# Will this change to a Trainium2 kernel pass its check?

The kernel runs 3 model parts in a row (bitnet, griffin, tinyllama) on the 8 cores of one Trainium2 chip. It is written with Tile and Bass and kept as a source tree under src/, which a build step joins into one file. The check builds it, runs it in the instruction-level simulator with the race detector on, and compares the outputs with a reference. The source before the change passes.

## The change

~~~diff
--- a/src/bitnet/inputs.py
+++ b/src/bitnet/inputs.py
@@ -23,6 +23,8 @@
 def turn(k):
     nc, a = k.nc, k.arena
     x, ident = a["b_xtok"], a["c_ident"]
+    nc.gpsimd.memset(a["b_ss"][:], 1.0)
+    squares(k, (0, 1))
     for i0 in range(0, KC, 3):
         n = min(3, KC - i0)
         ps = a.bank("tp", (128, 3, TOKENS), BF16)
@@ -33,16 +35,15 @@
                 )
         for i in range(n):
             dst, g = a["b_xT"][:, i0 + i, :], k.rows.col("b_ga", i0 + i)
-            if i == 1 and i0 > 6:
+            if (i0 + i) % 2:
                 nc.scalar.activation(dst, ps[:, i, :], ACT.Copy, scale=g)
             else:
                 nc.vector.tensor_scalar_mul(dst, ps[:, i, :], g)
-def squares(k):
+def squares(k, tiles):
     nc, a = k.nc, k.arena
-    ss = a["b_ss"]
-    nc.gpsimd.memset(ss[:], 1.0)
-    for t, (_, n) in enumerate(TILES):
-        nc.scalar.activation(a["b_junk"][:n], a["b_xtok"][:n, t, :], ACT.Square, accum_out=ss[:n, t : t + 1])
+    for t in tiles:
+        n = TILES[t][1]
+        nc.scalar.activation(a["b_junk"][:n], a["b_xtok"][:n, t, :], ACT.Square, accum_out=a["b_ss"][:n, t : t + 1])
 def scale(k):
     spread(k, k.arena["b_rb"][:], rstd(k, k.arena["b_ss"][:], D, EPS), TILES)
 def residual(k):
--- a/src/bitnet/mlp.py
+++ b/src/bitnet/mlp.py
@@ -52,7 +52,8 @@
         for m in range(4):
             banks.append(Sums(k, 1 if m == 3 else 2, n))
             k.marks[f"b_gate{c}"] = feed(m, order[:HALF])
-        r3 = scales(k, c, sums)
+            if m == 1:
+                r3 = scales(k, c, sums)
         feed(0, order[HALF:])
         spread(k, a[f"b_r3{c}"][:], r3, [(0, own), (own, own)])
     def group(m):
--- a/src/bitnet/plan.py
+++ b/src/bitnet/plan.py
@@ -34,8 +34,8 @@
         Buf("b_xrr", (128, OWNS), BF16, B_QKV, B_WO),
         Buf("b_wgu", (128, KC, 2, FFC), BF16, B_QKV, B_MLP),
         Buf("b_wgur", (128, KC, 2, 64), BF16, B_WO, B_MLP),
-        Buf("b_wd", (128, 3, D), BF16, B_MLP, B_DOWN),
-        Buf("b_wdr", (128, D), BF16, B_MLP, B_DOWN),
+        Buf("b_wd", (128, 3, D), BF16, B_WO, B_DOWN),
+        Buf("b_wdr", (128, D), BF16, B_WO, B_DOWN),
         Buf("b_gated", (128, 2, 2, CHUNKS[0][1]), F32, B_MLP, B_MLP),
     ]
     for c, (_, n) in enumerate(CHUNKS):
--- a/src/bitnet/proj.py
+++ b/src/bitnet/proj.py
@@ -27,7 +27,8 @@
     feed = lambda j, heads: sums[j].feed(0, [(outs[j][1](i), moving(k, c, landed, i, outs[j][2])) for i in heads])
     for heads in ARRIVALS[:2]:
         for j in range(3):
-            feed(j, heads)
+            last = feed(j, heads)
+    k.marks.setdefault("b_proj", last)
     for m in range(2):
         feed(m, ARRIVALS[2])
         nc.vector.tensor_add(x1[:, m, :], sums[m].ps[:], a["b_xr"][:, m, t0 : t0 + n])
--- a/src/bitnet/rotary.py
+++ b/src/bitnet/rotary.py
@@ -1,6 +1,7 @@
 from concourse import bass
 from src.bitnet.config import CHUNKS, OWN, SCALE, TILES, TOKENS
 from src.common.cores import BF16
+from src.common.mm import chain
 def tables(k):
     nc, a = k.nc, k.arena
     cs = a["b_cs"]
@@ -31,6 +32,7 @@
     t1, t2 = (a["b_turn"][:, k.turns % 2, i, :n] for i in range(2))
     nc.vector.tensor_mul(t1, ps, a["b_cosT"][:, row, :n])
     nc.vector.tensor_mul(t2, ps, a["b_sinT"][:, row, :n])
-    nc.vector.tensor_add(dst[0:64, :], t1[0:64, :], t2[64:128, :])
-    nc.vector.tensor_add(dst[64:128, :], t1[64:128, :], t2[0:64, :])
+    out = a.bank("acc", (128, n))
+    chain(nc, out[:], [(a["c_ident"][:], t1), (a["c_swap"][:], t2)])
+    nc.scalar.copy(dst, out[:])
 
--- a/src/common/consts.py
+++ b/src/common/consts.py
@@ -7,6 +7,7 @@
     return [
         Buf("c_ident", (128, 128), BF16, *ALWAYS),
         Buf("c_ones", (128, 128), BF16, *ALWAYS),
+        Buf("c_swap", (128, 128), BF16, *ALWAYS),
         Buf("c_ones8", (8, 1), F32, *ALWAYS),
         Buf("c_half", (8, 2), F32, *ALWAYS),
     ]
@@ -17,6 +18,8 @@
     nc.gpsimd.affine_select(
         ident[:], ones[:], pattern=[[-1, 128]], compare_op=ALU.is_equal, fill=0.0, base=0, channel_multiplier=1
     )
+    for h in range(2):
+        nc.gpsimd.tensor_copy(a["c_swap"][:, 64 * h : 64 * h + 64], ident[:, 64 - 64 * h : 128 - 64 * h])
     nc.vector.memset(a["c_ones8"][:], 1.0)
     for h in range(2):
         nc.vector.tensor_reduce(out=a["c_half"][:, h : h + 1], in_=ident[:8, h:8:2], op=ALU.add, axis=k.X)
--- a/src/griffin/gates.py
+++ b/src/griffin/gates.py
@@ -28,7 +28,6 @@
         for j, (name, bias) in enumerate((("g_tr", 2), ("g_ti", 4))):
             b = h[:, bias + m : bias + m + 1]
             nc.scalar.activation(a[name][:, m, :], banks[m][j], ACT.Tanh, bias=b, scale=0.5)
-    for m in range(2):
         s, keep = h[:, m : m + 1], a["g_tr"][:, m, :]
         nc.scalar.activation(keep, keep, ACT.Exp, bias=s, scale=s)
     for m in range(2):
--- a/src/griffin/inputs.py
+++ b/src/griffin/inputs.py
@@ -16,7 +16,8 @@
         for m in range(2):
             banks[j, m] = Sums(k, 1, TOKENS)
             feed(j, m, ORDER[:HALF])
-    scale = Rstd(k, rows, D, EPS)
+        if j == 0:
+            scale = Rstd(k, rows, D, EPS)
     feed(0, 0, ORDER[HALF:])
     scale.spread(rs[:])
     nc.gpsimd.memset(a["g_u"][:, :, : TAPS - 1], 0.0)
--- a/src/griffin/mlp.py
+++ b/src/griffin/mlp.py
@@ -20,7 +20,8 @@
         return last
     for m in range(GROUPS):
         feed(m, ORDER[:HALF])
-    scale = Rstd(k, rows, D, EPS)
+        if m == 1:
+            scale = Rstd(k, rows, D, EPS)
     for m in range(GROUPS):
         k.marks[f"g_gate{m}"] = feed(m, ORDER[HALF:])
         if m == 0:
--- a/src/schedule.py
+++ b/src/schedule.py
@@ -51,7 +51,6 @@
             tinyllama_in = griffin(k, griffin_in)
             tinyllama(k, *tinyllama_in)
 def bitnet_attention(k):
-    b_inputs.squares(k)
     k.rows.turn(k, first=True)
     b_inputs.turn(k)
     b_att.masks(k)
@@ -79,6 +78,9 @@
     for c in range(2):
         b_proj.project(k, c, mixes)
         x1.append(b_proj.hand_out(k, c))
+        if c == 0:
+            k.stream.hold(k.marks["b_proj"])
+            b_mlp.load_down(k)
     g_gates.constants(k)
     k.arena.enter(stages.B_MLP)
     for c in range(2):
@@ -97,7 +99,7 @@
     return x
 def load_griffin(k):
     k.stream.hold(k.marks["b_gate0"])
-    for load in (b_mlp.load_down, g_in.load, g_gates.load, g_proj.load, g_mlp.load):
+    for load in (g_in.load, g_gates.load, g_proj.load, g_mlp.load):
         load(k)
 def griffin(k, x):
     u = g_in.branches(k, *x)
~~~

## Review

The change moves b_wd and b_wdr to an earlier stage, adds c_swap, uses an acc bank in rotary and reorders statistics. Which files does src hold?

~~~text
$ wc -l src/*
    1 src/NAME
   98 src/bitnet/attention.py
   19 src/bitnet/config.py
   60 src/bitnet/inputs.py
   91 src/bitnet/mlp.py
   13 src/bitnet/output.py
   68 src/bitnet/plan.py
   50 src/bitnet/proj.py
   52 src/bitnet/qkv.py
   35 src/bitnet/rotary.py
  206 src/build.py
   58 src/common/arena.py
   22 src/common/consts.py
   11 src/common/cores.py
   70 src/common/exchange.py
   19 src/common/landing.py
   13 src/common/layout.py
   35 src/common/mm.py
   56 src/common/norms.py
   30 src/common/outputs.py
   54 src/common/rows.py
   13 src/common/rsqrt.py
    1 src/common/stages.py
   18 src/common/stream.py
   19 src/common/sums.py
   11 src/common/weave.py
    9 src/griffin/config.py
   47 src/griffin/gates.py
   15 src/griffin/handover.py
   45 src/griffin/inputs.py
   47 src/griffin/mlp.py
    5 src/griffin/output.py
   51 src/griffin/plan.py
   25 src/griffin/proj.py
   34 src/main.py
  136 src/schedule.py
  104 src/tinyllama/attention.py
   27 src/tinyllama/cache.py
   12 src/tinyllama/config.py
   26 src/tinyllama/output.py
   44 src/tinyllama/plan.py
   44 src/tinyllama/qkv.py
   33 src/tinyllama/rotary.py
 1827 total
~~~

The listing gave 43 files with 1827 lines in all: 41 kernel files, src/NAME and src/build.py. In what order do the first 80 lines of src/schedule.py enter stages and call the changed functions?

~~~text
$ cat -n src/schedule.py | sed -n '1,80p'
1	from concourse import mybir
2	from src.bitnet import attention as b_att
3	from src.bitnet import inputs as b_inputs
4	from src.bitnet import mlp as b_mlp
5	from src.bitnet import output as b_out
6	from src.bitnet import plan as b_plan
7	from src.bitnet import proj as b_proj
8	from src.bitnet import qkv as b_qkv
9	from src.bitnet import rotary as b_rot
10	from src.bitnet.config import SHARED
11	from src.common import consts, landing, norms, stages
12	from src.common.cores import Cores
13	from src.common.exchange import Exchange
14	from src.common.rows import Rows
15	from src.common.weave import weave
16	from src.griffin import gates as g_gates
17	from src.griffin import handover as g_hand
18	from src.griffin import inputs as g_in
19	from src.griffin import mlp as g_mlp
20	from src.griffin import output as g_out
21	from src.griffin import plan as g_plan
22	from src.griffin import proj as g_proj
23	from src.tinyllama import attention as t_att
24	from src.tinyllama import cache as t_cache
25	from src.tinyllama import output as t_out
26	from src.tinyllama import plan as t_plan
27	from src.tinyllama import qkv as t_qkv
28	from src.tinyllama import rotary as t_rot
29	ENGINE = mybir.EngineType
30	ORDERED = {ENGINE.PE, ENGINE.Activation, ENGINE.DVE, ENGINE.Pool, ENGINE.SP}
31	def buffers(rows):
32	    own = consts.buffers() + rows.buffers() + landing.buffers() + norms.buffers()
33	    return own + b_plan.buffers() + g_plan.buffers() + t_plan.buffers()
34	def vectors():
35	    rows = Rows()
36	    for add in (b_plan.rows, g_plan.rows, t_plan.rows):
37	        add(rows)
38	    return rows
39	def run(k):
40	    with k.tc.manual_schedule(engines=ORDERED):
41	        k.rows.load_rows(k, first=True)
42	        b_inputs.load(k)
43	        b_inputs.load_tables(k)
44	        k.cores = Cores(k.nc)
45	        b_qkv.load(k)
46	        b_proj.load(k)
47	        consts.make(k)
48	        with Exchange(k, k.landing.aps() + b_plan.landings(k) + k.outputs.aps()) as k.exchange:
49	            mixes = bitnet_attention(k)
50	            griffin_in = bitnet_mlp(k, mixes)
51	            tinyllama_in = griffin(k, griffin_in)
52	            tinyllama(k, *tinyllama_in)
53	def bitnet_attention(k):
54	    b_inputs.squares(k)
55	    k.rows.turn(k, first=True)
56	    b_inputs.turn(k)
57	    b_att.masks(k)
58	    k.rows.load_rows(k)
59	    b_inputs.load_residual(k)
60	    kv = b_qkv.kv(k)
61	    b_inputs.scale(k)
62	    b_rot.tables(k)
63	    b_mlp.load(k)
64	    q0 = b_qkv.q(k, 0)
65	    b_qkv.trade(k, kv)
66	    b_rot.query_tables(k)
67	    b_qkv.turn_q(k, 0, q0)
68	    for head in (1, SHARED):
69	        b_qkv.turn_q(k, head, b_qkv.q(k, head))
70	    k.arena.enter(stages.B_ATT)
71	    mixes = b_att.attention(k)
72	    k.arena.enter(stages.B_WO)
73	    k.rows.turn(k)
74	    b_inputs.residual(k)
75	    return mixes
76	def bitnet_mlp(k, mixes):
77	    b_mlp.pair_up(k)
78	    x1, y = [], {}
79	    for c in range(2):
80	        b_proj.project(k, c, mixes)
~~~

Lines 1 to 80 of src/schedule.py were shown: run() uses manual_schedule for five engines, and squares stands first on lines 54 to 56. Bank sizes per tag are not yet shown. Which PSUM pools, with how many buffers, does src/main.py set up?

~~~text
$ cat -n src/main.py | sed -n '1,34p'
1	from contextlib import ExitStack
2	from types import SimpleNamespace
3	from concourse import mybir
4	from src.common.arena import Arena
5	from src.common.landing import Landing
6	from src.common.outputs import Outputs
7	from src.common.stream import Stream
8	from src.griffin.plan import VECTORS
9	from src.schedule import buffers, run, vectors
10	ALL = ("core_a", "core_b", "hbm")
11	PAIR = ("core_a", "core_b")
12	BANKS = {"acc": 5, "tp": 2, "misc": 1}
13	def input_shard_spec():
14	    columns = [f"griffin_w_{n}" for n in ("y", "u", "r", "i", "o", "mgate", "mup")]
15	    columns += ["bitnet_w_gate", "bitnet_w_up", "griffin_taps", "tinyllama_w_o"]
16	    rows = ["bitnet_w_down", "griffin_w_mdown"]
17	    by_pair = ["bitnet_w_q"] + [f"tinyllama_w_{n}" for n in "qkv"]
18	    vectors = [f"griffin_{n}" for n in VECTORS] + ["tinyllama_g_a"]
19	    caches = ("tinyllama_k_past", "tinyllama_v_past")
20	    return (
21	        dict.fromkeys(columns, (None, ALL))
22	        | dict.fromkeys(rows, (ALL, None))
23	        | dict.fromkeys(by_pair, (None, PAIR))
24	        | dict.fromkeys(vectors, (ALL,))
25	        | dict.fromkeys(caches, ("hbm", PAIR, None, None))
26	    )
27	def tile_stack_bitnet_griffin_tinyllama_kernel(tc, ins, outs):
28	    with ExitStack() as stack:
29	        sbuf = stack.enter_context(tc.sbuf_pool(name="arena", bufs=1))
30	        psum = {t: stack.enter_context(tc.psum_pool(name="banks_" + t, bufs=n)) for t, n in BANKS.items()}
31	        k = SimpleNamespace(tc=tc, nc=tc.nc, ins=ins, outs=outs, rows=vectors(), X=mybir.AxisListType.X, marks={})
32	        k.arena = Arena(sbuf, psum, buffers(k.rows))
33	        k.rows.k, k.stream, k.landing, k.outputs = k, Stream(k), Landing(k), Outputs(k, 2)
34	        run(k)
~~~

The stage order up to B_WO is known; the inputs file of the changed squares and turn has not been shown. Which writers and readers do b_ss, b_xtok and b_junk have in it?

~~~text
$ cat -n src/bitnet/inputs.py | sed -n '1,60p'
1	from concourse import bass
2	from src.bitnet.config import CHUNKS, D, EPS, KC, MAIN, OWN, OWNS, REM0, TILES, TOKENS
3	from src.common.cores import BF16
4	from src.common.layout import own_columns
5	from src.common.mm import ACT
6	from src.common.norms import rstd, spread
7	def load(k):
8	    for t, (t0, n) in enumerate(TILES):
9	        k.stream.load(k.arena["b_xtok"][:n, t, :], k.ins["bitnet_x"][t0 : t0 + n, :], packet=2 * D)
10	def load_tables(k):
11	    for at, name in ((0, "cos"), (2, "sin")):
12	        src, dst = k.ins["bitnet_" + name], k.arena["b_cs"]
13	        k.stream.load(dst[:, :2, at, :], src[:256, :].rearrange("(q t) e -> t q e", t=128))
14	        k.stream.load(dst[:64, 2, at, :], src[256:, :])
15	def load_residual(k):
16	    a, cores, x = k.arena, k.cores, k.ins["bitnet_x"]
17	    main = x[:, bass.ds(cores.rank * MAIN, MAIN)]
18	    for t, (t0, n) in enumerate(TILES):
19	        k.stream.small(a["b_xrtok"][:n, t, :], main[t0 : t0 + n, :])
20	    for c, ((t0, _), own) in enumerate(zip(CHUNKS, OWN)):
21	        rows, cols = bass.ds(cores.half * own + t0, own), bass.ds(cores.pair * 128 + REM0, 128)
22	        k.stream.small(a["b_xrrtok"][:own, c, :], x[rows, cols])
23	def turn(k):
24	    nc, a = k.nc, k.arena
25	    x, ident = a["b_xtok"], a["c_ident"]
26	    for i0 in range(0, KC, 3):
27	        n = min(3, KC - i0)
28	        ps = a.bank("tp", (128, 3, TOKENS), BF16)
29	        for i in range(n):
30	            for t, (t0, m) in enumerate(TILES):
31	                nc.tensor.transpose(
32	                    ps[:, i, t0 : t0 + m], x[:m, t, (i0 + i) * 128 : (i0 + i + 1) * 128], ident[:m, :m]
33	                )
34	        for i in range(n):
35	            dst, g = a["b_xT"][:, i0 + i, :], k.rows.col("b_ga", i0 + i)
36	            if i == 1 and i0 > 6:
37	                nc.scalar.activation(dst, ps[:, i, :], ACT.Copy, scale=g)
38	            else:
39	                nc.vector.tensor_scalar_mul(dst, ps[:, i, :], g)
40	def squares(k):
41	    nc, a = k.nc, k.arena
42	    ss = a["b_ss"]
43	    nc.gpsimd.memset(ss[:], 1.0)
44	    for t, (_, n) in enumerate(TILES):
45	        nc.scalar.activation(a["b_junk"][:n], a["b_xtok"][:n, t, :], ACT.Square, accum_out=ss[:n, t : t + 1])
46	def scale(k):
47	    spread(k, k.arena["b_rb"][:], rstd(k, k.arena["b_ss"][:], D, EPS), TILES)
48	def residual(k):
49	    nc, a = k.nc, k.arena
50	    ident = a["c_ident"]
51	    for m in range(2):
52	        ps = a.bank("tp", (128, TOKENS), BF16)
53	        for t, (t0, n) in enumerate(TILES):
54	            nc.tensor.transpose(ps[:, t0 : t0 + n], own_columns(a["b_xrtok"][:n, t, :], m), ident[:n, :n])
55	        nc.vector.tensor_copy(a["b_xr"][:, m, :], ps[:])
56	    ps = a.bank("tp", (128, OWNS), BF16)
57	    for c, own in enumerate(OWN):
58	        at = c * OWN[0]
59	        nc.tensor.transpose(ps[:, at : at + own], a["b_xrrtok"][:own, c, :], ident[:own, :own])
60	    nc.vector.tensor_copy(a["b_xrr"][:], ps[:])
~~~

Rotary gains a matmul chain into an acc bank. What is the whole of src/bitnet/rotary.py, and what sources do t1 and t2 have?

~~~text
$ cat -n src/bitnet/rotary.py | sed -n '1,35p'
1	from concourse import bass
2	from src.bitnet.config import CHUNKS, OWN, SCALE, TILES, TOKENS
3	from src.common.cores import BF16
4	def tables(k):
5	    nc, a = k.nc, k.arena
6	    cs = a["b_cs"]
7	    for q, n in ((slice(0, 2), 128), (slice(2, 3), 64)):
8	        nc.gpsimd.tensor_copy(cs[:n, q, 1, :], cs[:n, q, 0, :])
9	        nc.gpsimd.tensor_scalar_mul(cs[:n, q, 3, :], cs[:n, q, 2, :], -1.0)
10	    for i, name in enumerate(("b_cosT", "b_sinT")):
11	        ps = a.bank("tp", (128, TOKENS), BF16)
12	        for t, (t0, n) in enumerate(TILES):
13	            nc.tensor.transpose(
14	                ps[:, t0 : t0 + n],
15	                cs[:n, t, 2 * i : 2 * i + 2, :].rearrange("t h e -> t (h e)"),
16	                a["c_ident"][:n, :n],
17	            )
18	        nc.vector.tensor_mul(a[name][:, 0, :], a["b_rb"][:], ps[:])
19	def query_tables(k):
20	    a = k.arena
21	    for name in ("b_cosT", "b_sinT"):
22	        t = a[name]
23	        k.nc.gpsimd.tensor_scalar_mul(t[:, 1, :], t[:, 0, :], SCALE)
24	        for c, ((t0, _), own) in enumerate(zip(CHUNKS, OWN)):
25	            at = c * OWN[0]
26	            k.nc.vector.tensor_copy(t[:, 2, at : at + own], t[:, 1, bass.ds(k.cores.half * own + t0, own)])
27	def turn(k, dst, ps, row):
28	    nc, a = k.nc, k.arena
29	    n = dst.shape[-1]
30	    k.turns = getattr(k, "turns", -1) + 1
31	    t1, t2 = (a["b_turn"][:, k.turns % 2, i, :n] for i in range(2))
32	    nc.vector.tensor_mul(t1, ps, a["b_cosT"][:, row, :n])
33	    nc.vector.tensor_mul(t2, ps, a["b_sinT"][:, row, :n])
34	    nc.vector.tensor_add(dst[0:64, :], t1[0:64, :], t2[64:128, :])
35	    nc.vector.tensor_add(dst[64:128, :], t1[64:128, :], t2[0:64, :])
~~~

The chain helper is newly imported by rotary. How does src/common/mm.py issue its matmuls, and what does it return?

~~~text
$ cat -n src/common/mm.py | sed -n '1,35p'
1	from concourse import mybir
2	ACT = mybir.ActivationFunctionType
3	ALU = mybir.AluOpType
4	BANK = 512
5	def chain(nc, out, terms):
6	    terms = list(terms)
7	    for i, (lhsT, rhs) in enumerate(terms):
8	        last = nc.tensor.matmul(out, lhsT=lhsT, rhs=rhs, start=i == 0, stop=i == len(terms) - 1)
9	    return last
10	def side_by_side(nc, outs, steps):
11	    steps = list(steps)
12	    for i, terms in enumerate(steps):
13	        for out, (lhsT, rhs) in zip(outs, terms, strict=True):
14	            nc.tensor.matmul(out, lhsT=lhsT, rhs=rhs, start=i == 0, stop=i == len(steps) - 1)
15	class Sums:
16	    def __init__(self, k, groups, n):
17	        assert groups * n <= BANK
18	        self.k, self.n, self.fed = k, n, False
19	        self.ps = k.arena.bank("acc", (128, groups * n))
20	    def feed(self, group, terms):
21	        for lhsT, rhs in terms:
22	            out = self.ps[:, group * self.n : (group + 1) * self.n]
23	            last = self.k.nc.tensor.matmul(
24	                out, lhsT=lhsT, rhs=rhs, start=not self.fed, stop=True, skip_group_check=True
25	            )
26	            self.fed = True
27	        return last
28	    def __getitem__(self, group):
29	        return self.ps[:, group * self.n : (group + 1) * self.n]
30	def evacuate(k, dst, ps):
31	    k.evacuated = getattr(k, "evacuated", -1) + 1
32	    if k.evacuated % 2:
33	        k.nc.scalar.copy(dst, ps)
34	    else:
35	        k.nc.vector.tensor_copy(dst, ps)
~~~

The callers of the rotation are b_qkv.turn_q and trade by the schedule. Which banks are open when the rotation is called in src/bitnet/qkv.py?

~~~text
$ cat -n src/bitnet/qkv.py | sed -n '1,52p'
1	from concourse import bass
2	from src.bitnet import rotary
3	from src.bitnet.config import CHUNKS, DH, KC, OWN, OWNS, SHARED, TILES, TOKENS
4	from src.common.cores import BF16
5	from src.common.mm import chain, side_by_side
6	from src.common.layout import in_blocks
7	def load(k):
8	    a, half, pair = k.arena, k.cores.half, k.cores.pair
9	    w = {n: in_blocks(k.ins["bitnet_w_" + n]) for n in "kvq"}
10	    for i in range(0, KC, 10):
11	        for j, name in enumerate("kv"):
12	            k.stream.load(a["b_wkv"][:, i : i + 10, j, :], w[name][:, i : i + 10, bass.ds((pair + half) * DH, DH)])
13	    for i in range(0, KC, 10):
14	        k.stream.load(a["b_wq"][:, i : i + 10, :], w["q"][:, i : i + 10, bass.ds(half * 2 * DH, 3 * DH)], packet=6 * DH)
15	def kv(k):
16	    nc, a = k.nc, k.arena
17	    xT, w = a["b_xT"], a["b_wkv"]
18	    ps = [a.bank("acc", (128, TOKENS)) for _ in range(2)]
19	    side_by_side(
20	        nc, [p[:] for p in ps], [[(w[:, i, j, :], xT[:, i, :]) for j in range(2)] for i in range(KC)]
21	    )
22	    return ps
23	def trade(k, ps):
24	    nc, a = k.nc, k.arena
25	    rotary.turn(k, a["b_kT"][:, 0, :], ps[0][:], 0)
26	    nc.vector.tensor_mul(a["b_vT"][:], ps[1][:], a["b_rb"][:])
27	    v, vs = a["b_v"], a.bank("tp", (128, 3 * DH), BF16)
28	    for t, (t0, n) in enumerate(TILES):
29	        nc.tensor.transpose(vs[:n, t * DH : (t + 1) * DH], a["b_vT"][:, t0 : t0 + n], a["c_ident"][:])
30	    parts = ((128, slice(0, 2 * DH)), (TILES[2][1], slice(2 * DH, 3 * DH)))
31	    for n, cols in parts:
32	        nc.scalar.copy(v[:n, 0, cols], vs[:n, cols])
33	    k.exchange.to_sibling(
34	        (a["b_kT"][:, 1, :], a["b_kT"][:, 0, :]), *((v[:n, 1, cols], v[:n, 0, cols]) for n, cols in parts)
35	    )
36	def q(k, head):
37	    a, half = k.arena, k.cores.half
38	    xT = a["b_xT"]
39	    cols = bass.ds((1 - half) * 2 * DH, DH) if head == SHARED else bass.ds(half * DH + head * DH, DH)
40	    w = a["b_wq"][:, :, cols]
41	    ps = a.bank("acc", (128, OWNS if head == SHARED else TOKENS))
42	    if head != SHARED:
43	        chain(k.nc, ps[:], ((w[:, i, :], xT[:, i, :]) for i in range(KC)))
44	        return ps
45	    for c, ((t0, _), own) in enumerate(zip(CHUNKS, OWN)):
46	        tokens, at = bass.ds(half * own + t0, own), c * OWN[0]
47	        chain(k.nc, ps[:, at : at + own], ((w[:, i, :], xT[:, i, tokens]) for i in range(KC)))
48	    return ps
49	def turn_q(k, head, ps):
50	    a = k.arena
51	    dst = a["b_qsT"][:] if head == SHARED else a["b_qT"][:, head, :]
52	    rotary.turn(k, dst, ps[:], 2 if head == SHARED else 1)
~~~

BANKS gives acc five buffers; in program order kv takes two, q one, and the new rotations add one each. Rstd is called earlier than before in the change. What does Rstd or rstd take in banks and scratch tiles in src/common/norms.py?

~~~text
$ cat -n src/common/norms.py | sed -n '1,56p'
1	from src.common.arena import Buf
2	from src.common.consts import ALWAYS
3	from src.common.cores import BF16, F32
4	from src.common.mm import ALU, chain
5	from src.common.rsqrt import rsqrt
6	TILE = 128
7	def buffers():
8	    return [
9	        Buf("n_cols", (TILE, 4, 4), F32, *ALWAYS),
10	        Buf("n_diag", (TILE, 2, 2, TILE), BF16, *ALWAYS),
11	    ]
12	def own_sums(k, row, squares):
13	    nc = k.nc
14	    ps, at = k.arena.bank("misc", (1, 512)), 0
15	    for group in squares:
16	        m = group[0].shape[-1]
17	        chain(nc, ps[:, at : at + m], [(k.arena["c_ones"][:, 0:1], sq) for sq in group])
18	        at += m
19	    nc.vector.tensor_copy(row, ps[:, :at])
20	def share_sums(k, name, row):
21	    rows = k.landing.sums(name, row.shape[-1])
22	    k.exchange.gather((rows, row, "R p n -> S (R p) n"))
23	    return rows
24	def tiles(n):
25	    count = n if n <= TILE else n // 2
26	    return [(t, count) for t in range(0, n, count)]
27	def rstd(k, sums, width, eps, cube=False):
28	    p, j = sums.shape
29	    mean, r, step = (k.arena["n_cols"][:p, i, :j] for i in range(3))
30	    k.nc.vector.tensor_scalar(mean, sums, 1.0 / width, eps, op0=ALU.mult, op1=ALU.add)
31	    rsqrt(k, r, mean, step)
32	    if cube:
33	        k.nc.vector.tensor_mul(step, r, r)
34	        k.nc.vector.tensor_mul(r, step, r)
35	    return r
36	def spread(k, out, r, spans):
37	    nc, a = k.nc, k.arena
38	    ps = a.bank("misc", (128, 512))
39	    for j, (t0, n) in enumerate(spans):
40	        hi, lo = (a["n_diag"][:n, j % 2, i, :n] for i in range(2))
41	        ident, col = a["c_ident"][:n, :n], r[:n, j : j + 1]
42	        nc.vector.tensor_scalar_mul(hi, ident, col)
43	        nc.vector.scalar_tensor_tensor(lo, ident, col, hi, op0=ALU.mult, op1=ALU.subtract)
44	        for i, part in enumerate((hi, lo)):
45	            nc.tensor.matmul(ps[:, t0 : t0 + n], lhsT=a["c_ones"][:n, :], rhs=part, start=i == 0, stop=i == 1)
46	    end = spans[-1][0] + spans[-1][1]
47	    nc.scalar.copy(out, ps[:, :end])
48	class Rstd:
49	    def __init__(self, k, rows, width, eps):
50	        self.k, self.spans = k, tiles(rows.shape[-1])
51	        ps, ones = k.arena.bank("misc", (TILE, 4)), k.arena["c_ones8"][:]
52	        for j, (t0, n) in enumerate(self.spans):
53	            k.nc.tensor.matmul(ps[:n, j : j + 1], lhsT=rows[:, t0 : t0 + n], rhs=ones, start=True, stop=True)
54	        self.r = rstd(k, ps[: self.spans[0][1], : len(self.spans)], width, eps)
55	    def spread(self, out):
56	        spread(self.k, out, self.r, self.spans)
~~~

src/bitnet/inputs.py uses names from the bitnet configuration. Which values have D, KC, TOKENS, CHUNKS and OWN?

~~~text
$ cat -n src/bitnet/config.py | sed -n '1,19p'
1	D = 2560
2	KC = D // 128
3	DH = 128
4	HPP = 5
5	SHARED = 2
6	GROUPS = 4
7	TOKENS = 320
8	CHUNKS = ((0, 256), (256, 64))
9	OWN = (128, 32)
10	OWNS = sum(OWN)
11	TILES = ((0, 128), (128, 128), (256, 64))
12	MIX = 2 * TOKENS + OWNS
13	MAIN = 256
14	REM0 = 2048
15	FF = 3456
16	FFC = FF // 8
17	SCALE = 0.088388348
18	EPS = 1e-06
19	TAIL = 16 * CHUNKS[0][1] + 8 * OWN[0]
~~~

Nothing in the change calls squares with tile 2, while b_ss is filled with 1.0 and rstd reads it whole; this may leave tokens 256 to 319 unsummed. Who calls squares or touches b_ss over all of src?

~~~text
$ grep -rnE 'squares\(|b_ss|load_down|marks|rstd\(|Rstd\(|b_inputs\.turn|rotary\.turn' src
src/main.py:31:        k = SimpleNamespace(tc=tc, nc=tc.nc, ins=ins, outs=outs, rows=vectors(), X=mybir.AxisListType.X, marks={})
src/griffin/gates.py:26:                k.marks["g_gates"] = banks[m].feed(j, [(own_columns(w[:, i, j, :], m), x[i]) for i in part])
src/griffin/inputs.py:19:    scale = Rstd(k, rows, D, EPS)
src/griffin/mlp.py:10:def load_down(k):
src/griffin/mlp.py:23:    scale = Rstd(k, rows, D, EPS)
src/griffin/mlp.py:25:        k.marks[f"g_gate{m}"] = feed(m, ORDER[HALF:])
src/schedule.py:54:    b_inputs.squares(k)
src/schedule.py:56:    b_inputs.turn(k)
src/schedule.py:99:    k.stream.hold(k.marks["b_gate0"])
src/schedule.py:100:    for load in (b_mlp.load_down, g_in.load, g_gates.load, g_proj.load, g_mlp.load):
src/schedule.py:106:    k.stream.hold(k.marks["g_gates"])
src/schedule.py:114:    k.stream.hold(k.marks["g_gate0"])
src/schedule.py:115:    for load in (g_mlp.load_down, t_cache.load_weights, t_cache.load_values):
src/common/sums.py:18:    k.marks["added"] = sums.feed(0, [(ident, landed[:, r * n : (r + 1) * n]) for r in range(8)])
src/common/norms.py:27:def rstd(k, sums, width, eps, cube=False):
src/common/norms.py:54:        self.r = rstd(k, ps[: self.spans[0][1], : len(self.spans)], width, eps)
src/tinyllama/qkv.py:22:    scale = Rstd(k, sums, D, EPS)
src/bitnet/inputs.py:40:def squares(k):
src/bitnet/inputs.py:42:    ss = a["b_ss"]
src/bitnet/inputs.py:47:    spread(k, k.arena["b_rb"][:], rstd(k, k.arena["b_ss"][:], D, EPS), TILES)
src/bitnet/mlp.py:12:def load_down(k):
src/bitnet/mlp.py:29:    return rstd(k, ps[:, :2], D, EPS, cube=True)
src/bitnet/mlp.py:54:            k.marks[f"b_gate{c}"] = feed(m, order[:HALF])
src/bitnet/plan.py:11:        Buf("b_ss", (128, 3), F32, B_QKV, B_QKV),
src/bitnet/qkv.py:25:    rotary.turn(k, a["b_kT"][:, 0, :], ps[0][:], 0)
src/bitnet/qkv.py:52:    rotary.turn(k, dst, ps[:], 2 if head == SHARED else 1)
~~~

The grep over src showed squares called at src/schedule.py line 54 alone and b_ss read through src/bitnet/inputs.py line 47; the change replaces that call with squares(k, (0, 1)). What does the check on the changed kernel return?

## Verdict

1. The old squares memset b_ss to 1.0 and summed x squared for every TILES entry, that is tiles 0, 1 and 2 (src/bitnet/inputs.py 43-45). The grep shows one caller, schedule line 54. The change removes it; turn sums tiles (0, 1), and no added line sums tile 2.
2. scale (inputs.py 46-47) passes all three columns to rstd. Column 2 stays 1.0, so tokens 256 to 319 get a finite but wrong rstd. b_rb scales V (qkv.py 26) and the rotary tables (rotary.py 18), hence K and Q. This hazard fires. The memset makes it no unwritten read.
3. Rotary: c_swap exchanges the halves, giving the old sums. acc has 5 buffers (main.py 12): kv 2, q0 1, two outputs; the next q reuses kv's first bank, already read in trade. Closed.
4. Early Rstd: in src/griffin/mlp.py only feeds stand between it and spread, so n_cols and the misc bank survive. Closed.
5. Heaviest risk: step 2, wrong values.

Forecast: wrong values.

## The check

~~~text
tile_stack_bitnet_griffin_tinyllama.py: 41 modules, 1674 lines
Relative error of output 0 in the simulator: 2.643e+01
Relative error of output 1 in the simulator: 6.934e-03
Relative error of output 2 in the simulator: 6.990e-03
E   AssertionError: relative error 2.642888e+01 > 2e-2 in output 0
E   assert 26.4288847728059 < 0.02
1 failed
~~~

## Finding the cause

The check returned a relative error of 26.43 in output 0, while outputs 1 and 2 show about 0.007, so it fails on values as forecast. Does summing tile 2 at the end of turn bring output 0 below 0.02?

The check names output 0 with relative error 2.642888e+01 against a limit of 2e-2. The changed turn in src/bitnet/inputs.py fills b_ss with 1.0 and calls squares(k, (0, 1)), and the change removed the old call at src/schedule.py line 54 that covered every entry of TILES. TILES has three entries, the third for tokens 256 to 319, so column 2 of b_ss keeps 1.0 for its 64 rows. scale then feeds rstd with this 1.0 in place of the sum of squares, and spread writes the wrong factor into b_rb, which enters K and Q through the rotary tables and V through trade. The line squares(k, (0, 1)), without a later one for tile 2, set the failure off.

~~~diff
--- a/src/bitnet/inputs.py
+++ b/src/bitnet/inputs.py
@@ -39,6 +39,7 @@
                 nc.scalar.activation(dst, ps[:, i, :], ACT.Copy, scale=g)
             else:
                 nc.vector.tensor_scalar_mul(dst, ps[:, i, :], g)
+    squares(k, (2,))
 def squares(k, tiles):
     nc, a = k.nc, k.arena
     for t in tiles:
~~~

The check will likely pass: the third column of b_ss receives its sum on the Activation engine after the copies of turn and before scale, so output 0 should fall below 0.02. The first two tiles stay ahead of the transposes of turn.

~~~text
tile_stack_bitnet_griffin_tinyllama.py: 41 modules, 1675 lines
Relative error of output 0 in the simulator: 5.388e-03
Relative error of output 1 in the simulator: 6.934e-03
Relative error of output 2 in the simulator: 6.990e-03
1 passed
~~~

## Why

The change drops the call of squares in src/schedule.py that covered every entry of TILES; turn in src/bitnet/inputs.py now calls squares(k, (0, 1)) alone. Column 2 of b_ss, for tokens 256 to 319, therefore keeps the 1.0 of the memset. scale passes all three columns to rstd and spreads the result into b_rb, which scales V in trade and the rotary tables used for K and Q. The check gave output 0 a relative error of 26.43 against a limit of 0.02. With squares(k, (2,)) added at the end of turn, and nothing else altered, that error was 0.005388 and the check passed. In these runs output 0 held where each of the three columns of b_ss received its sum of squares before scale read it, and failed where one column kept its fill value.

Read before the verdict: src/schedule.py:1-80, src/main.py:1-34, src/bitnet/inputs.py:1-60, src/bitnet/rotary.py:1-35, src/common/mm.py:1-35, src/bitnet/qkv.py:1-52, src/common/norms.py:1-56, src/bitnet/config.py:1-19.
